# Will this change to a Trainium2 kernel pass its check?

The kernel runs 3 model parts in a row (electra, cnx2, lstm) on the 8 cores of one Trainium2 chip. It is written with Tile and Bass and kept as a source tree under src/, which a build step joins into one file. The check builds it, runs it in the instruction-level simulator with the race detector on, and compares the outputs with a reference. The source before the change passes.

## The change

~~~diff
--- a/src/cnx2/conv.py
+++ b/src/cnx2/conv.py
@@ -27,6 +27,7 @@
     copied = [(act, act(nc.scalar.activation(half("c_u", 0), us[0], Act.Copy)))]
     pe.hold(nc.vector, conved[1])
     copied.append((dve, dve(nc.vector.tensor_copy(out=half("c_u", 1), in_=us[1]))))
+    spin(env, s, (1, 0), 1)
     total = s.take((2, 1))[:, PAD:PAD + OWN]
     for h in range(2):
         copied[h][0].hold(nc.tensor, copied[h][1])
--- a/src/cnx2/layer.py
+++ b/src/cnx2/layer.py
@@ -1,7 +1,6 @@
 from src.cnx2 import conv, ffn, finish, prepare, response
 from src.common.exchange import Mail
 from src.common.pe import spin
-from src.electra import leave
 def run(env, s, loads):
     h_mail, a_mail, y_mail = ([Mail(env, f"c_{n}{h}", renew=h == 1) for h in range(2)] for n in "hay")
     z_mail = Mail(env, "c_z", renew=True)
@@ -18,18 +17,15 @@
         if b == 0:
             prepare.diagonals(env, s, 1, 2, 5)
         load(h_mail[1])
-        spin(env, s, (1, 0), (13, 16)[b])
-        if b == 1:
-            s.need(env.nc.gpsimd, "c_hall1")
-            leave.share(env, s)
+        spin(env, s, (1, 0), (13, 20)[b])
         ffn.up(env, s, b)
         response.share(env, s, b, z_mail)
         ffn.down(env, s, b, 0, a_mail, {1: lambda: response.weigh(env, s)})
         ffn.down(env, s, b, 1, y_mail, {})
         finish.add(env, s)
         response.factor(env, s)
+        load(y_mail[1])
         if b == 0:
-            load(y_mail[1])
             prepare.diagonals(env, s, 1, 5, 7)
         spin(env, s, (2, 0), 4)
         finish.add_weighed(env, s, b == 1)
--- a/src/electra/ffn.py
+++ b/src/electra/ffn.py
@@ -1,7 +1,7 @@
 from concourse import mybir
 from concourse.alu_op_type import AluOpType as Op
 from src.common import tables
-from src.common.pe import transpose
+from src.common.pe import spin, transpose
 from src.electra.config import D, KEEP
 from src.electra.rows import normalize
 Act = mybir.ActivationFunctionType
@@ -17,6 +17,7 @@
         ps = s.take(bank)[:, 0:KEEP]
         dve.hold(nc.tensor, marks[k])
         m = pe(transpose(env, ps, a["e_nx"][:, 128 * k:128 * k + 128], ident[0:KEEP, 0:KEEP]))
+        spin(env, s, (2, 0), 1 if k < 3 else 3)
         if k % 2:
             pe.hold(nc.scalar, m)
             evac.append((act, act(nc.scalar.activation(a["e_nT"][:, k, :], ps, Act.Identity, bias=col[:, 4 + k:5 + k], scale=col[:, k:k + 1]))))
--- a/src/electra/leave.py
+++ b/src/electra/leave.py
@@ -1,7 +1,7 @@
 from concourse import mybir
 from concourse.alu_op_type import AluOpType as Op
 from src.common.exchange import Mail
-from src.common.pe import transpose
+from src.common.pe import spin, transpose
 from src.electra.config import A_ROWS, B_ROWS, HALO, KEEP, WIN
 Act = mybir.ActivationFunctionType
 def turn(env, s, marks):
@@ -11,6 +11,7 @@
         ps = s.take(bank)[:, 0:WIN]
         dve.hold(nc.tensor, marks[k])
         m = pe(transpose(env, ps, a["e_nx"][0:WIN, 128 * k:128 * k + 128], ident[0:WIN, 0:WIN]))
+        spin(env, s, (2, 0), 1 if k < 3 else 5)
         if k % 2:
             pe.hold(nc.scalar, m)
             s.give(bank, act, act(nc.scalar.activation(xb[:, k, :], ps, Act.Identity, bias=col[:, 12 + k:13 + k], scale=col[:, 8 + k:9 + k])))
--- a/src/lstm/layer.py
+++ b/src/lstm/layer.py
@@ -2,6 +2,7 @@
 from src.common import tables
 from src.common.exchange import Mail
 from src.common.pe import spin
+from src.electra import leave
 from src.lstm import prepare, rows
 from src.lstm.config import GROUP, SLOTS, STEPS
 from src.lstm.post import Post
@@ -61,6 +62,8 @@
         rec.bias(i + 1)
         rec.gates_x(i + 1, range(0, 8))
     rec.share(i)
+    if i == 3:
+        leave.share(env, s)
     for name in names:
         if name.split(".")[1] in SENDS and not name.endswith("share_out"):
             stage(posts, name)
--- a/src/schedule.py
+++ b/src/schedule.py
@@ -27,12 +27,11 @@
         thin = lambda queue, a, b: lloads.w_back(env, queue)[a:b]
         w0, w1 = (cloads.weights(env, b) for b in range(2))
         electra.run(env, s, cloads.small(env, 0),
-                    lambda: w0[0:1] + thin("sp", 0, 18) + w0[1:] + lloads.initial(env),
+                    lambda: w0 + thin("sp", 0, 18) + lloads.initial(env),
                     lambda i: ((lloads.state(env), cloads.small(env, 1)), (thin("pool", 18, 32),))[i])
         w_in, mlp = lloads.w_in(env), lloads.mlp(env)
         wo, up, md = mlp[0:8], mlp[8:12], mlp[12:15]
-        pauses = [w1[0:1] + w_in[0:3], w1[1:] + w_in[3:6], w_in[6:8], lloads.mlp_small(env) + wo[0:2] + up[0:1], wo[2:4] + up[1:2],
-                  wo[4:6] + up[2:3], wo[6:8] + up[3:4], md[0:1], [], md[1:2], md[2:3]]
+        pauses = [w1[0:1], w1[1:] + w_in[0:6], w_in[6:8], up + lloads.mlp_small(env), wo[0:4], wo[4:8], md[0:1], [], md[1:2], [], md[2:3]]
         cnx2.run(env, s, pauses)
         posts = lstm.run(env, s, pauses)
         banks = [b[:] for b in env.arena.banks]
~~~

## Review

The change moves leave.share from src/cnx2/layer.py into src/lstm/layer.py, adds spin bursts, and reorders loads in src/schedule.py. What does src/schedule.py look like in full?

~~~text
$ cat -n src/schedule.py | sed -n '1,70p'
1	from src.cnx2 import layer as cnx2
2	from src.cnx2 import loads as cloads
3	from src.common import columns, constants, exchange
4	from src.common.lines import section
5	from src.common.map import place
6	from src.electra import layer as electra
7	from src.electra import leave
8	from src.electra import loads as eloads
9	from src.lstm import layer as lstm
10	from src.lstm import loads as lloads
11	from src.lstm import rows as lrows
12	def start(env, s):
13	    nc, groups = env.nc, env.stream.issue_groups
14	    x, small = eloads.first(env)
15	    env.stream.issue(s, x)
16	    env.read_core_index("sp")
17	    groups(s, nc.scalar, small[0:2], small[2:3], small[3:])
18	    constants.build(env, s, 3072)
19	    exchange.hello(env, s)
20	    env.read_core_index("pool")
21	    groups(s, nc.gpsimd, eloads.residual(env), eloads.rows(env), columns.loads(env, "e_stage", eloads.vectors(env)))
22	def run(env):
23	    place(env.arena)
24	    constants.identity(env)
25	    with section(env, "main") as s:
26	        start(env, s)
27	        thin = lambda queue, a, b: lloads.w_back(env, queue)[a:b]
28	        w0, w1 = (cloads.weights(env, b) for b in range(2))
29	        electra.run(env, s, cloads.small(env, 0),
30	                    lambda: w0[0:1] + thin("sp", 0, 18) + w0[1:] + lloads.initial(env),
31	                    lambda i: ((lloads.state(env), cloads.small(env, 1)), (thin("pool", 18, 32),))[i])
32	        w_in, mlp = lloads.w_in(env), lloads.mlp(env)
33	        wo, up, md = mlp[0:8], mlp[8:12], mlp[12:15]
34	        pauses = [w1[0:1] + w_in[0:3], w1[1:] + w_in[3:6], w_in[6:8], lloads.mlp_small(env) + wo[0:2] + up[0:1], wo[2:4] + up[1:2],
35	                  wo[4:6] + up[2:3], wo[6:8] + up[3:4], md[0:1], [], md[1:2], md[2:3]]
36	        cnx2.run(env, s, pauses)
37	        posts = lstm.run(env, s, pauses)
38	        banks = [b[:] for b in env.arena.banks]
39	        for line in (s.pe, s.act, s.dve):
40	            s.done(line, line.n, *banks)
41	    leave.store(env)
42	    lrows.store(env)
43	    for p in posts:
44	        p.store()
~~~

The lines so far did not show the bodies of leave.turn, leave.share and leave.store. Which tiles, banks and queues does src/electra/leave.py use?

~~~text
$ cat -n src/electra/leave.py | sed -n '1,80p'
1	from concourse import mybir
2	from concourse.alu_op_type import AluOpType as Op
3	from src.common.exchange import Mail
4	from src.common.pe import transpose
5	from src.electra.config import A_ROWS, B_ROWS, HALO, KEEP, WIN
6	Act = mybir.ActivationFunctionType
7	def turn(env, s, marks):
8	    nc, a, ident, col, pe, act, dve, xb = env.nc, env.arena, env.arena["ident"], env.arena["col_a"], s.pe, s.act, s.dve, env.arena["c_xb"]
9	    for k in range(4):
10	        bank = (1 + k // 2, k % 2)
11	        ps = s.take(bank)[:, 0:WIN]
12	        dve.hold(nc.tensor, marks[k])
13	        m = pe(transpose(env, ps, a["e_nx"][0:WIN, 128 * k:128 * k + 128], ident[0:WIN, 0:WIN]))
14	        if k % 2:
15	            pe.hold(nc.scalar, m)
16	            s.give(bank, act, act(nc.scalar.activation(xb[:, k, :], ps, Act.Identity, bias=col[:, 12 + k:13 + k], scale=col[:, 8 + k:9 + k])))
17	        else:
18	            pe.hold(nc.vector, m)
19	            s.give(bank, dve, dve(nc.vector.tensor_scalar(out=xb[:, k, :], in0=ps, scalar1=col[:, 8 + k:9 + k], scalar2=col[:, 12 + k:13 + k], op0=Op.mult, op1=Op.add)))
20	    act.hold(nc.vector, act.n)
21	    dve.hold(nc.vector, dve.n)
22	    s.need(nc.vector, "edge")
23	    for i, edge in enumerate((slice(0, HALO), slice(WIN - HALO, WIN))):
24	        dve(nc.vector.tensor_scalar(out=xb[:, 0:4, edge], in0=xb[:, 0:4, edge], scalar1=a["edge"][:, i:i + 1], scalar2=None, op0=Op.mult))
25	    s.note("c_xb", (dve, dve.n))
26	    s.done(pe, pe.n, "e_nx")
27	    s.done(act, act.n, "col_a")
28	    s.done(dve, dve.n, "col_a")
29	def share(env, s):
30	    a, mail = env.arena, Mail(env, "e_y0")
31	    s.need(env.nc.gpsimd, "e_y0")
32	    mail.send(env, a["e_y0all"][:], a["e_y0"][:], "repeat", "R p f -> S p R f")
33	    mail.close(s, ["e_y0all"], ["e_y0"])
34	def store(env):
35	    nc, a, y = env.nc, env.arena, env.outs[0]
36	    al = a["e_y0all"]
37	    nc.sync.dma_start(out=y[256:640, :].rearrange("(r p) d -> p r d", p=B_ROWS), in_=al[HALO:HALO + B_ROWS, :, :])
38	    nc.sync.dma_start(out=y[0:256, :].rearrange("(r p) d -> p r d", p=A_ROWS), in_=al[WIN:KEEP, :, :])
~~~

Hazards to settle: the life of e_y0 and e_y0all, PSUM banks overwritten by the new spins. The import line in src/schedule.py names src/common/lines.py. What do Section.done, give, take and need do there?

~~~text
$ cat -n src/common/lines.py | sed -n '1,60p'
1	from contextlib import contextmanager
2	class Line:
3	    def __init__(self, tc, name, step=1, fresh=False):
4	        self.sem, self.step, self.n, self.name = tc.alloc_semaphore(name, fresh=fresh), step, 0, name
5	    def __call__(self, inst):
6	        inst.then_inc(self.sem, self.step)
7	        self.n += self.step
8	        return self.n
9	    def hold(self, engine, mark):
10	        engine.wait_ge(self.sem, mark)
11	class Section:
12	    def __init__(self, env, done):
13	        self.env, self.done_at, self.board, self.credit = env, done, {}, {}
14	        self.pe, self.act, self.dve, self.pool = env.lines
15	    def done(self, line, mark, *names):
16	        whole = [self.env.arena[n][:] if isinstance(n, str) else self.env.arena.pair_of(n) for n in names]
17	        self.done_at.setdefault((line.sem, mark), []).extend(whole)
18	    def close_lines(self):
19	        for line in (*self.env.lines, *self.env.transfers):
20	            if line.n:
21	                self.done_at.setdefault((line.sem, line.n), [])
22	    def note(self, name, *marks):
23	        self.board[name] = marks
24	    def need(self, engine, *names):
25	        for name in names:
26	            for line, mark in self.board[name]:
27	                line.hold(engine, mark)
28	    def meet(self, *engines):
29	        for engine in engines:
30	            for line in self.env.lines:
31	                line.hold(engine, line.n)
32	    def give(self, bank, line, mark):
33	        self.credit[bank] = (line, mark)
34	    def take(self, bank):
35	        if bank in self.credit:
36	            line, mark = self.credit.pop(bank)
37	            line.hold(self.env.nc.tensor, mark)
38	        return self.env.arena.banks[bank[0]][:, bank[1], :]
39	@contextmanager
40	def section(env, name):
41	    done = {}
42	    with env.tc.tile_critical(name=name, done=done):
43	        sec = Section(env, done)
44	        yield sec
45	        sec.close_lines()
~~~

The import lines name src/common/pe.py as the home of spin, which no print has shown yet. Which bank slot does spin write, which operands does it read, and what does it wait for?

~~~text
$ cat -n src/common/pe.py | sed -n '1,50p'
1	def zero(env, bank):
2	    a = env.arena
3	    return env.nc.tensor.matmul(bank, lhsT=a["ones"][:], rhs=a["zeros"][:], start=True, stop=True)
4	def spin(env, s, bank, n):
5	    ps = s.take(bank)
6	    for _ in range(n):
7	        zero(env, ps)
8	def transpose(env, out, src, ident):
9	    return env.nc.tensor.matmul(out, lhsT=src, rhs=ident, start=True, stop=True)
~~~

The import line in src/schedule.py names src/common/map.py as the place of the memory map. Where do e_y0 and e_y0all lie, and who shares their bytes?

~~~text
$ cat -n src/common/map.py | sed -n '1,80p'
1	from src.cnx2 import plan as cnx2
2	from src.common import constants
3	from src.common.arena import TOTAL
4	from src.electra import plan as electra
5	from src.lstm import plan as lstm
6	def place(a):
7	    small = a.stack(0, constants.PLAN + cnx2.CONSTS + cnx2.SHARED + lstm.CONSTS)
8	    weights = a.stack(small, electra.WEIGHTS)
9	    assert a.stack(small, lstm.MLP + lstm.POST_ROWS) <= weights
10	    kept = a.stack(weights, electra.KEPT + cnx2.MAIL + cnx2.KEPT)
11	    state = a.stack(kept, lstm.STATE)
12	    bridge = a.stack(state, electra.CONSTS + electra.BRIDGE)
13	    work = max(a.stack(bridge, electra.FRONT), a.stack(bridge, electra.BACK), a.stack(state, cnx2.WORK))
14	    cweights = a.stack(work, cnx2.WEIGHTS)
15	    assert a.stack(work, lstm.POST) <= cweights
16	    end = a.stack(cweights, lstm.RECUR + lstm.STORED)
17	    assert end <= TOTAL
~~~

The map line stacks electra.KEPT, electra.CONSTS, electra.BRIDGE, electra.FRONT and electra.BACK at named places. In which of these lists do e_y0, e_y0all, e_nx and e_nT stand?

~~~text
$ cat -n src/electra/plan.py | sed -n '1,70p'
1	from src.common.arena import BF16, F32
2	from src.electra.config import D, E, HEADS, KEEP
3	WEIGHTS = [
4	    ("e_wqk", (128, 4, 128), BF16), ("e_wv", (128, 4, 64), BF16), ("e_wo", (64, HEADS, D), BF16),
5	    ("e_wup", (128, 4, 2048), BF16), ("e_wdown", (128, 16, D), BF16),
6	    ("e_brow", (128, 2048), BF16),
7	]
8	CONSTS = [
9	    ("e_bqk", (128, 1), BF16), ("e_bqk32", (128, 1), F32), ("e_bv", (64, 1), BF16), ("e_bv32", (64, 1), F32),
10	    ("e_vec", (KEEP, 6, D), BF16),
11	    ("e_res", (KEEP, D), BF16), ("e_stage", (16, 128), BF16), ("col_a", (128, 16), F32),
12	]
13	BRIDGE = [
14	    ("e_mixT", (64, 648), BF16), ("e_mixR", (64, HEADS, KEEP), BF16), ("e_x1", (KEEP, D), F32), ("e_bias", (KEEP, D), F32), ("e_mv", (KEEP, 8), F32),
15	]
16	FRONT = [
17	    ("e_x", (128, 5, D), BF16), ("e_xT", (128, 4, 640), BF16), ("e_qT", (64, 640), BF16), ("e_kT", (64, 640), BF16),
18	    ("e_v", (128, 5, E), BF16), ("e_p", (128, 2, 640), BF16), ("e_pT", (128, 2, 5, 128), BF16), ("e_max", (128, 8), F32), ("e_sum", (128, 8), F32),
19	]
20	BACK = [
21	    ("e_t", (KEEP, D), F32), ("e_stats", (KEEP, 24), F32), ("e_nx", (KEEP, D), BF16),
22	    ("e_nT", (128, 4, KEEP), BF16), ("e_hid", (128, 16, KEEP), BF16),
23	]
24	KEPT = [("e_y0", (KEEP, D), BF16), ("e_y0all", (KEEP, HEADS, D), BF16)]
~~~

Both takes and gives of the PSUM bank slots decide the spin hazards. Where in src are slots taken, given or spun, and with which bank numbers?

~~~text
$ grep -rnE 'take\(|give\(|spin\(|bank = |banks\[' src
src/electra/layer.py:14:    spin(env, s, (2, 0), 8)
src/electra/layer.py:16:    spin(env, s, (2, 0), 6)
src/electra/layer.py:23:    spin(env, s, (2, 0), 8)
src/electra/rows.py:26:        s.give((0, h), dve, m)
src/electra/rows.py:38:        ps = s.take((0, half))[0:KEEP, 0:HALF]
src/electra/leave.py:10:        bank = (1 + k // 2, k % 2)
src/electra/leave.py:11:        ps = s.take(bank)[:, 0:WIN]
src/electra/leave.py:16:            s.give(bank, act, act(nc.scalar.activation(xb[:, k, :], ps, Act.Identity, bias=col[:, 12 + k:13 + k], scale=col[:, 8 + k:9 + k])))
src/electra/leave.py:19:            s.give(bank, dve, dve(nc.vector.tensor_scalar(out=xb[:, k, :], in0=ps, scalar1=col[:, 8 + k:9 + k], scalar2=col[:, 12 + k:13 + k], op0=Op.mult, op1=Op.add)))
src/electra/ffn.py:16:        bank = (1 + k // 2, k % 2)
src/electra/ffn.py:17:        ps = s.take(bank)[:, 0:KEEP]
src/electra/ffn.py:26:        s.give(bank, *evac[k])
src/electra/ffn.py:34:        bank = s.take(BANKS[g])
src/electra/ffn.py:45:        s.give(BANKS[g], act, done[g])
src/electra/ffn.py:56:        ps = s.take((0, half))[0:KEEP, 0:HALF]
src/electra/attend.py:20:            ps = s.take((n % 2, i))
src/electra/attend.py:25:        peaked[n] = dve(nc.vector.tensor_reduce(out=a["e_max"][:, n:n + 1], in_=a.banks[n % 2][:, :, 0:320], axis=mybir.AxisListType.XY, op=Op.max, negate=True))
src/electra/attend.py:30:        expd[n] = act(nc.scalar.activation(a["e_p"][:, n % 2, :].rearrange("p (i c) -> p i c", i=2), a.banks[n % 2][:, :, 0:320], Act.Exp,
src/electra/attend.py:33:            s.give((n % 2, i), act, expd[n])
src/electra/attend.py:40:        p, pt, bank = a["e_p"][:, n % 2, :], a["e_pT"][:, n % 2, :, :], (2, n % 2)
src/electra/attend.py:41:        ps = s.take(bank)
src/electra/attend.py:50:        s.give(bank, act, copied[n])
src/electra/attend.py:52:        pt, t, bank = a["e_pT"][:, n % 2, :, :], ORDER[n], (3, n % 2)
src/electra/attend.py:53:        mx = s.take(bank)[0:64, 0:128]
src/electra/attend.py:61:        s.give(bank, dve, kept[n])
src/electra/qkv.py:13:        bank = (t % 2, t // 2 % 2)
src/electra/qkv.py:14:        ps = s.take(bank)
src/electra/qkv.py:25:        s.give(bank, *copied[t])
src/electra/qkv.py:29:        qk, v = a.banks[2][:, t // 4, 128 * (t % 4):128 * (t % 4) + 128], a.banks[3][:, 0, 64 * t:64 * t + 64]
src/electra/qkv.py:38:        m = dve(nc.vector.tensor_scalar(out=a["e_qT"][:, cols], in0=a.banks[2][0:64, i, 0:width], scalar1=a["e_bqk32"][0:64, :], scalar2=0.125, op0=Op.add, op1=Op.mult))
src/electra/qkv.py:40:        s.give((2, i), act, act(nc.scalar.activation(a["e_kT"][:, cols], a.banks[2][64:128, i, 0:width], Act.Identity, bias=a["e_bqk32"][64:128, :])))
src/electra/qkv.py:57:    m = dve(nc.vector.tensor_copy(out=a["e_v"][:], in_=a.banks[3][:, 0, 0:320].rearrange("p (t e) -> p t e", t=TILES)))
src/electra/qkv.py:58:    s.give((3, 0), dve, m)
src/cnx2/layer.py:21:        spin(env, s, (1, 0), (13, 16)[b])
src/cnx2/layer.py:34:        spin(env, s, (2, 0), 4)
src/cnx2/response.py:26:    bank, den = s.take((0, 0))[:, PAD:PAD + 24], a["c_den"]
src/cnx2/response.py:33:    s.give((0, 0), dve, m)
src/cnx2/conv.py:13:        ps = s.take((0, h))[:, PAD:PAD + HALF]
src/cnx2/conv.py:24:    us = [a.banks[0][:, h, PAD:PAD + HALF].rearrange("p (k t) -> p k t", k=HK) for h in range(2)]
src/cnx2/conv.py:30:    total = s.take((2, 1))[:, PAD:PAD + OWN]
(89 lines in all)
~~~

The grep showed k=2 taking slot (2, 0) at src/electra/leave.py lines 10-11 and src/electra/ffn.py lines 16-17, the very slot of the new spins in ffn.py and leave.py; spin writes it with no pe count. In ffn.py, does anything keep such a write behind the evacuation of k=2?

~~~text
$ cat -n src/electra/ffn.py | sed -n '1,65p'
1	from concourse import mybir
2	from concourse.alu_op_type import AluOpType as Op
3	from src.common import tables
4	from src.common.pe import transpose
5	from src.electra.config import D, KEEP
6	from src.electra.rows import normalize
7	Act = mybir.ActivationFunctionType
8	HALF = D // 2
9	GROUP = 4
10	BANKS = ((3, 0), (3, 1), (1, 0), (1, 1))
11	def up(env, s, marks, beside):
12	    nc, a, ident, col, pe, act, dve = env.nc, env.arena, env.arena["ident"], env.arena["col_a"], s.pe, s.act, s.dve
13	    evac = []
14	    s.need(nc.scalar, "col_a")
15	    for k in range(4):
16	        bank = (1 + k // 2, k % 2)
17	        ps = s.take(bank)[:, 0:KEEP]
18	        dve.hold(nc.tensor, marks[k])
19	        m = pe(transpose(env, ps, a["e_nx"][:, 128 * k:128 * k + 128], ident[0:KEEP, 0:KEEP]))
20	        if k % 2:
21	            pe.hold(nc.scalar, m)
22	            evac.append((act, act(nc.scalar.activation(a["e_nT"][:, k, :], ps, Act.Identity, bias=col[:, 4 + k:5 + k], scale=col[:, k:k + 1]))))
23	        else:
24	            pe.hold(nc.vector, m)
25	            evac.append((dve, dve(nc.vector.tensor_scalar(out=a["e_nT"][:, k, :], in0=ps, scalar1=col[:, k:k + 1], scalar2=col[:, 4 + k:5 + k], op0=Op.mult, op1=Op.add))))
26	        s.give(bank, *evac[k])
27	    tables.warm(env, s, Act.Gelu_apprx_tanh)
28	    beside()
29	    for line, m in evac:
30	        line.hold(nc.tensor, m)
31	    env.stream.hold(nc.tensor, "e_brow")
32	    done = []
33	    for g in range(4):
34	        bank = s.take(BANKS[g])
35	        env.stream.hold(nc.tensor, "e_wup", first=g + 1)
36	        for i in range(GROUP):
37	            m, ps = GROUP * g + i, bank[:, 128 * i:128 * i + KEEP]
38	            nc.tensor.matmul(ps, lhsT=a["e_brow"][:, 128 * m:128 * m + 128], rhs=a["ones"][:, 0:KEEP], start=True, stop=False)
39	            for k in range(4):
40	                mm = nc.tensor.matmul(ps, lhsT=a["e_wup"][:, k, 128 * m:128 * m + 128], rhs=a["e_nT"][:, k, :], start=False, stop=k == 3)
41	        mark = pe(mm)
42	        pe.hold(nc.scalar, mark)
43	        src = bank.rearrange("p (i c) -> p i c", i=GROUP)[:, :, 0:KEEP]
44	        done.append(act(nc.scalar.activation(a["e_hid"][:, GROUP * g:GROUP * g + GROUP, :], src, Act.Gelu_apprx_tanh)))
45	        s.give(BANKS[g], act, done[g])
46	    tables.warm(env, s, Act.Sqrt)
47	    s.done(pe, pe.n, "e_wup", "e_brow", "e_nT")
48	    s.done(act, act.n, "e_nT")
49	    s.done(dve, dve.n, "e_nT")
50	    return done
51	def down(env, s, hid):
52	    nc, a, vec, pe, pool = env.nc, env.arena, env.arena["e_vec"], s.pe, s.pool
53	    parts = []
54	    for half in range(2):
55	        env.stream.hold(nc.tensor, "e_wdown", first=half + 1)
56	        ps = s.take((0, half))[0:KEEP, 0:HALF]
57	        for k in range(16):
58	            if half == 0 and k % GROUP == 0:
59	                s.act.hold(nc.tensor, hid[k // GROUP])
60	            mm = nc.tensor.matmul(ps, lhsT=a["e_hid"][:, k, :], rhs=a["e_wdown"][:, k, HALF * half:HALF * half + HALF], start=k == 0, stop=k == 15)
61	        parts.append((ps, pe(mm)))
62	    s.note("e_weights_free", (pe, pe.n))
63	    marks = normalize(env, s, parts, "e_x1")
64	    s.dve.hold(nc.gpsimd, marks[-1])
65	    m = pool(nc.gpsimd.tensor_tensor(out=a["e_y0"][:], in0=a["e_nx"][:], in1=vec[:, 4, :], op=Op.mult))
~~~

The lines did not yet show the callers of the two turns. In src/electra/layer.py, in what order do ffn, leave.turn and the existing (2, 0) spins run?

~~~text
$ cat -n src/electra/layer.py | sed -n '1,50p'
1	from src.cnx2 import prepare as cnx2
2	from src.common.pe import spin
3	from src.electra import attend, ffn, leave, loads, qkv, rows
4	from src.lstm import prepare as lstm
5	def run(env, s, small, behind_mix, by_pool):
6	    issue, groups = env.stream.issue, env.stream.issue_groups
7	    env.stream.hold(env.nc.sync, "e_wv")
8	    issue(s, loads.second(env) + small)
9	    qkv.run(env, s)
10	    attend.run(env, s)
11	    issue(s, loads.third(env) + behind_mix(), gate=s.board["e_mix_sent"][0])
12	    rows.between(env, s)
13	    groups(s, env.nc.gpsimd, *by_pool(0))
14	    spin(env, s, (2, 0), 8)
15	    marks = rows.mix_out(env, s)
16	    spin(env, s, (2, 0), 6)
17	    hid = ffn.up(env, s, marks, lambda: cnx2.diagonals(env, s, 0, 3, 7))
18	    cnx2.cols(env, s, 1, (2, 0))
19	    lstm.initial(env, s, (2, 1))
20	    groups(s, env.nc.gpsimd, *by_pool(1))
21	    cnx2.diagonals(env, s, 1, 0, 2)
22	    marks = ffn.down(env, s, hid)
23	    spin(env, s, (2, 0), 8)
24	    leave.turn(env, s, marks)
~~~

spin multiplies ones by zeros, whose shapes no print has shown. In src/common/constants.py, how wide is zeros, and does the product cover the columns that a transpose fills?

~~~text
$ cat -n src/common/constants.py | sed -n '1,45p'
1	from concourse import bass, masks
2	from src.common.arena import BF16, F32
3	PLAN = [
4	    ("ident", (128, 128), BF16), ("ones", (128, 128), BF16), ("mean32", (128, 128), F32), ("part", (128, 32), BF16), ("zeros", (128, 512), BF16),
5	    ("half", (128, 4), F32), ("eps5", (128, 1), F32), ("eps6", (128, 1), F32), ("tiny", (128, 1), F32), ("edge", (128, 2), F32), ("edges", (128, 9), F32), ("warm", (1, 32), F32), ("hello", (1, 8), F32),
6	]
7	def identity(env):
8	    masks.make_identity(env.nc, env.arena["ident"][:])
9	def build(env, s, hid):
10	    nc, a = env.nc, env.arena
11	    values = (("ones", 1.0), ("zeros", 0.0), ("part", 1 / 128), ("mean32", 1 / hid), ("eps5", 1e-5), ("eps6", 1e-6), ("tiny", 1e-30))
12	    for name, value in values:
13	        s.note(name, (s.dve, s.dve(nc.vector.memset(a[name][:], value))))
14	    s.dve(nc.vector.memset(a["half"][:, 0:2], -0.5))
15	    s.note("half", (s.dve, s.dve(nc.vector.memset(a["half"][:, 2:4], 0.5))))
16	    s.done(s.dve, s.dve.n, "half", "ones", "zeros", "part", "mean32", "eps5", "eps6", "tiny")
17	    nc.gpsimd.memset(a["edges"][:], 1.0)
18	    z = s.pool(nc.gpsimd.memset(a["e_brow"][:], 0.0))
19	    s.pool.hold(nc.gpsimd, z)
20	    nc.gpsimd.memset(a["edges"][:, 0:1], 0.0)
21	    z = s.pool(nc.gpsimd.memset(a["edges"][:, 8:9], 0.0))
22	    s.pool.hold(nc.gpsimd, z)
23	    s.note("edges", (s.pool, z))
24	def edge_masks(env, s):
25	    m = s.pool(env.nc.gpsimd.tensor_copy(out=env.arena["edge"][:], in_=env.arena["edges"][:, bass.ds(env.pid["pool"], 2)]))
26	    s.note("edge", (s.pool, m))
27	    s.done(s.pool, m, "edge", "edges")
~~~

The bank grep put cnx2 sums at (2, 1) and conv output at pair 0, while the new conv spin uses (1, 0). In src/cnx2/conv.py, where does the unread data sit at that point?

~~~text
$ cat -n src/cnx2/conv.py | sed -n '1,70p'
1	from concourse import mybir
2	from concourse.alu_op_type import AluOpType as Op
3	from src.cnx2.config import CH, HK, KT, OWN, PAD, TAPS
4	from src.common import tables
5	from src.common.pe import spin
6	from src.common.views import repeat
7	Act = mybir.ActivationFunctionType
8	HALF = HK * OWN
9	def conv(env, s, b, source):
10	    nc, a, out = env.nc, env.arena, []
11	    s.need(nc.tensor, "c_xb", f"c_diag{b}")
12	    for h in range(2):
13	        ps = s.take((0, h))[:, PAD:PAD + HALF]
14	        for i in range(HK):
15	            for j in range(TAPS):
16	                mm = nc.tensor.matmul(ps[:, OWN * i:OWN * i + OWN], lhsT=a[f"c_diag{b}"][:, KT * j + HK * h + i, :],
17	                                      rhs=a["c_xb"][:, source(HK * h + i), j:j + OWN], start=j == 0, stop=j == TAPS - 1)
18	        out.append(s.pe(mm))
19	    s.done(s.pe, s.pe.n, f"c_diag{b}", "c_xb")
20	    return out
21	def norm(env, s, conved):
22	    nc, a, pe, act, dve = env.nc, env.arena, s.pe, s.act, s.dve
23	    mean, std, rstd = a["c_mean"], a["c_std"], a["c_rstd"]
24	    us = [a.banks[0][:, h, PAD:PAD + HALF].rearrange("p (k t) -> p k t", k=HK) for h in range(2)]
25	    half = lambda name, h: a[name][:, HK * h:HK * h + HK, :]
26	    pe.hold(nc.scalar, conved[0])
27	    copied = [(act, act(nc.scalar.activation(half("c_u", 0), us[0], Act.Copy)))]
28	    pe.hold(nc.vector, conved[1])
29	    copied.append((dve, dve(nc.vector.tensor_copy(out=half("c_u", 1), in_=us[1]))))
30	    total = s.take((2, 1))[:, PAD:PAD + OWN]
31	    for h in range(2):
32	        copied[h][0].hold(nc.tensor, copied[h][1])
33	        for k in range(HK * h, HK * h + HK):
34	            mm = nc.tensor.matmul(total, lhsT=a["ones"][:], rhs=a["c_u"][:, k, :], start=k == 0, stop=k == KT - 1)
35	    m = pe(mm)
36	    spin(env, s, (1, 0), 2)
37	    pe.hold(nc.vector, m)
38	    m = dve(nc.vector.tensor_scalar(out=mean[:], in0=total, scalar1=1.0 / CH, scalar2=None, op0=Op.mult))
39	    s.give((2, 1), dve, m)
40	    dve.hold(nc.vector, m)
41	    squares = s.take((2, 0))[:, PAD:PAD + OWN]
42	    act.hold(nc.vector, copied[0][1])
43	    for h in range(2):
44	        m = dve(nc.vector.tensor_tensor(out=half("c_c", h), in0=us[h], in1=repeat(mean[:], HK), op=Op.subtract))
45	        s.give((0, h), dve, m)
46	        dve.hold(nc.scalar, m)
47	        m = act(nc.scalar.activation(half("c_sq", h), half("c_c", h), Act.Square))
48	        act.hold(nc.tensor, m)
49	        for k in range(HK * h, HK * h + HK):
50	            mm = nc.tensor.matmul(squares, lhsT=a["ones"][:], rhs=a["c_sq"][:, k, :], start=k == 0, stop=k == KT - 1)
51	    m = pe(mm)
52	    pe.hold(nc.scalar, m)
53	    m = act(nc.scalar.activation(std[:], squares, Act.Sqrt, scale=1.0 / CH, bias=a["eps6"][:]))
54	    s.give((2, 0), act, m)
55	    act.hold(nc.vector, m)
56	    m = dve(nc.vector.reciprocal(rstd[:], std[:]))
57	    dve.hold(nc.vector, m)
58	    for h in range(2):
59	        out = a[f"c_h{h}"][:].rearrange("p (k t) -> p k t", k=HK)
60	        s.note(f"c_h{h}", (dve, dve(nc.vector.tensor_tensor(out=out, in0=half("c_c", h), in1=repeat(rstd[:], HK), op=Op.mult))))
61	    tables.warm(env, s, Act.Gelu_apprx_tanh)
62	    s.done(pe, pe.n, "c_u", "c_sq")
63	    s.done(act, act.n, "c_u", "c_sq", "c_c", "c_std")
64	    s.done(dve, dve.n, "c_u", "c_mean", "c_c", "c_std", "c_rstd", "c_h0", "c_h1")
65	def share(env, s, mails):
66	    for h in range(2):
67	        s.need(env.nc.gpsimd, f"c_h{h}")
68	        m = mails[h].send(env, env.arena[f"c_hall{h}"][:], env.arena[f"c_h{h}"][:], "repeat", "R p f -> S p R f")
69	        s.note(f"c_hall{h}", (mails[h].arrived, m))
~~~

The lines read leave the k=2 spin in both turns without a wait.

## Verdict

1. The change adds spin(2, 0) after each transpose in src/electra/ffn.py (line 19) and leave.py (line 13), and moves leave.share to lstm step 3.
2. Both turns use bank = (1 + k // 2, k % 2), so k=2 transposes into (2, 0). take pops any credit there (lines.py 34-37); give comes after the evacuation is issued (ffn.py 26, leave.py 19).
3. Before, the PE wrote nothing more to (2, 0) until a later take that waited for that credit.
4. Now spin at k=2 takes (2, 0) with no credit, hence no wait, and zero (pe.py 3) writes the slot: zeros is 512 columns wide (constants.py 4), so it covers the transposed columns. The DVE tensor_scalar (ffn.py 25, leave.py 19) waits for the transpose count m, and nothing orders it with the spin. It may also read zeros. The spin at k=3 waits for the k=2 evacuation; those at k=0 and k=1 touch a slot whose transpose comes later on the PE.
5. e_y0 and e_y0all lie in electra.KEPT, which map.py places apart, so the later send likely holds.
6. Conv's spin uses (1, 0), while us sits in pair 0.
7. Heaviest: step 4, a data race in ffn.up first.

Forecast: data race.

## The check

~~~text
tile_stack_electra_cnx2_lstm.py: 41 modules, 1595 lines
E   concourse.bass_interp.WorkerRaceCondition: Worker process crashed during simulation: 5 (exit code 1)
E   Worker 5 raised bass_rust.PsumBankConflict: PSUM bank conflict (core 4): DVE READ(pair2) and the earlier PE WRITE(pair2) both use PSUM bank 4, partitions 0-31, and nothing orders them: the earlier instruction is PE instruction #158 and engine DVE is only synchronized with PE instructions through #157. Two engines may not access one 2048-byte PSUM bank within the same 32-partition quadrant at the same time, reads included and whether or not their bytes overlap (here partitions 0-127 on PE and 0-127 on DVE): the bank is one single-ported RAM per partition and the hardware does not arbitrate. On trn2 the NEFF runs to completion and NRT reports TRAINIUM_NC_ERROR_TYPE_PSUM_COLLISION (NRT_EXEC_COMPLETED_WITH_ERR, code 1004), a colliding read can return corrupted data and a colliding Activation or DVE write is mostly dropped; measured for every pairing of a PE write, an Activation read or write and a DVE read or write in one block, clean across quadrants and across banks. Order the two with a semaphore wait, or put them on different banks. (neuron-cc's scheduler fences such pairs, in a 
E   Prior Instruction I-717 :  PE Matmult out=[dt.float32@pair2_set:[[1024, 128], [1, 512]]] in=[dt.bfloat16@timed_kernel/zeros_100_set:[[512, 128], [1, 512]], dt.bfloat16@timed_kernel/ones_97_set:[[128, 128], [1, 128]]] start_tensor_calc=True stop_tensor_calc=True tile_size=(128, 128) tile_position=(0, 0)  layer=timed_kernel
E   Current Instruction I-719 : DVE TensorScalarPtr wait:S[pe]>=32 out=[dt.bfloat16@timed_kernel/e_nT_183_set+172:[[344, 128], [1, 86]]] in=[dt.float32@pair2_set:[[1024, 128], [1, 86]], dt.float32@timed_kernel/col_a_165_set+2:[[16, 128], [1, 1]], dt.float32@timed_kernel/col_a_165_set+6:[[16, 128], [1, 1]]] op0=AluOpType.mult reverse0=False op1=AluOpType.add reverse1=False apply_transpose=False is_tensor_scalar_addr=False is_scalar_tensor_tensor=False is_tensor_tensor_scan=False negate_second_output=False  update:S[dve]++1 layer=timed_kernel
E   Prior WRITE AP: PhysicalAccessPattern(ap=[[1024, 128], [1, 512]], offset=0, dtype=dt.float32, dynamic_ap_info=None, memref='pair2', memsetref='pair2_set', shape_register=None, bass_ap=None)
E   Current READ AP: PhysicalAccessPattern(ap=[[1024, 128], [1, 86]], offset=0, dtype=dt.float32, dynamic_ap_info=None, memref='pair2', memsetref='pair2_set', shape_register=None, bass_ap=None)
E   Prior Instruction Traceback:
E     File "test_sim_stack_electra_cnx2_lstm.py", line 1161, in test_tile_stack_electra_cnx2_lstm
E       _rtest()
E     File "test_sim_stack_electra_cnx2_lstm.py", line 867, in test_tile_stack_electra_cnx2_lstm
E       _ret = tile_stack_electra_cnx2_lstm_kernel(tc, ins, outs)
E     File "src/main.py:13, in tile_stack_electra_cnx2_lstm_kernel
E       schedule__run(common_env__Env(tc, ins, outs))
E     File "src/schedule.py:29, in schedule__run
E       electra_layer__run(env, s, cnx2_loads__small(env, 0),
E     File "src/electra/layer.py:17, in electra_layer__run
E       hid = electra_ffn__up(env, s, marks, lambda: cnx2_prepare__diagonals(env, s, 0, 3, 7))
E     File "src/electra/ffn.py:20, in electra_ffn__up
E       common_pe__spin(env, s, (2, 0), 1 if k < 3 else 3)
E     File "src/common/pe.py:7, in common_pe__spin
E       common_pe__zero(env, ps)
E     File "src/common/pe.py:3, in common_pe__zero
E       return env.nc.tensor.matmul(bank, lhsT=a["ones"][:], rhs=a["zeros"][:], start=True, stop=True)
E   Current Instruction Traceback:
E     File "test_sim_stack_electra_cnx2_lstm.py", line 1161, in test_tile_stack_electra_cnx2_lstm
E       _rtest()
E     File "test_sim_stack_electra_cnx2_lstm.py", line 867, in test_tile_stack_electra_cnx2_lstm
E       _ret = tile_stack_electra_cnx2_lstm_kernel(tc, ins, outs)
E     File "src/main.py:13, in tile_stack_electra_cnx2_lstm_kernel
E       schedule__run(common_env__Env(tc, ins, outs))
E     File "src/schedule.py:29, in schedule__run
E       electra_layer__run(env, s, cnx2_loads__small(env, 0),
E     File "src/electra/layer.py:17, in electra_layer__run
E       hid = electra_ffn__up(env, s, marks, lambda: cnx2_prepare__diagonals(env, s, 0, 3, 7))
E     File "src/electra/ffn.py:26, in electra_ffn__up
E       evac.append((dve, dve(nc.vector.tensor_scalar(out=a["e_nT"][:, k, :], in0=ps, scalar1=col[:, k:k + 1], scalar2=col[:, 4 + k:5 + k], op0=electra_ffn__Op.mult, op1=electra_ffn__Op.add))))
1 failed
~~~

## Finding the cause

The check named a PSUM conflict on pair2 from ffn.py line 20, the k=2 spin. A slot free during both turns is wanted, and (3, 0) is a candidate. Which src/common code takes, gives or reads slots?

~~~text
$ grep -rnE 'take\(|give\(|banks\[|def turn|def cols|def initial|turn\(env' src/common
src/common/lines.py:32:    def give(self, bank, line, mark):
src/common/lines.py:34:    def take(self, bank):
src/common/lines.py:38:        return self.env.arena.banks[bank[0]][:, bank[1], :]
src/common/columns.py:10:def turn(env, s, stage, rows, bank, f32, bf16=None):
src/common/columns.py:12:    ps = s.take(bank).bitcast(BF16)[:, 0:rows]
src/common/columns.py:19:    s.give(bank, s.dve, m)
src/common/columns.py:20:    s.done(s.pe, s.pe.n, stage, "ident", a.banks[bank[0]][:])
src/common/columns.py:21:    s.done(s.dve, m, f32, *([bf16] if bf16 else []), a.banks[bank[0]][:])
src/common/fold.py:3:    nc, ps = env.nc, s.take(bank)
src/common/fold.py:10:    s.give(bank, s.dve, m)
src/common/pe.py:5:    ps = s.take(bank)
~~~

The earlier grep showed (3, n % 2) taken and given in src/electra/attend.py at lines 52-61. Is the last reader of (3, 0) there the one whose count is given, so that a take waits for it?

~~~text
$ cat -n src/electra/attend.py | sed -n '36,85p'
36	        act.hold(nc.vector, expd[n])
37	        dve.hold(nc.vector, dve(nc.vector.reciprocal(total, total)))
38	        normed[n] = dve(nc.vector.tensor_scalar_mul(p, p, total))
39	    def turn(n):
40	        p, pt, bank = a["e_p"][:, n % 2, :], a["e_pT"][:, n % 2, :, :], (2, n % 2)
41	        ps = s.take(bank)
42	        dve.hold(nc.tensor, normed[n])
43	        for k in range(TILES):
44	            mm = nc.tensor.transpose(ps.bitcast(BF16)[:, 128 * k:128 * k + 128], p[:, 128 * k:128 * k + 128], ident[:])
45	        turned[n] = pe(mm)
46	        pe.hold(nc.scalar, turned[n])
47	        if n >= 2:
48	            pe.hold(nc.scalar, mixed[n - 2])
49	        copied[n] = act(nc.scalar.activation(pt, ps.bitcast(BF16)[:, 0:640].rearrange("p (k c) -> p k c", k=TILES), Act.Copy))
50	        s.give(bank, act, copied[n])
51	    def combine(n):
52	        pt, t, bank = a["e_pT"][:, n % 2, :, :], ORDER[n], (3, n % 2)
53	        mx = s.take(bank)[0:64, 0:128]
54	        act.hold(nc.tensor, copied[n])
55	        for k in range(TILES):
56	            mm = nc.tensor.matmul(mx, lhsT=a["e_v"][:, k, :], rhs=pt[:, k, :], start=k == 0, stop=k == TILES - 1)
57	        mixed[n] = pe(mm)
58	        pe.hold(nc.vector, mixed[n])
59	        at = HALO + 128 * (t - 2) if t >= 2 else A_AT + 128 * t
60	        kept[n] = dve(nc.vector.tensor_scalar(out=mix[:, at:at + 128], in0=mx, scalar1=a["e_bv32"][:], scalar2=None, op0=Op.add))
61	        s.give(bank, dve, kept[n])
62	    s.need(nc.tensor, "e_qk", "e_v")
63	    scores(0)
64	    scores(1)
65	    peak(0)
66	    soften(0)
67	    peak(1)
68	    for n in range(TILES + 1):
69	        if n + 1 < TILES:
70	            soften(n + 1)
71	        if n + 2 < TILES:
72	            scores(n + 2)
73	        if n < TILES:
74	            normalize(n)
75	            turn(n)
76	        if n + 2 < TILES:
77	            peak(n + 2)
78	        if n:
79	            combine(n - 1)
80	        if n == 3:
81	            dve.hold(nc.gpsimd, kept[2])
82	            pool.hold(nc.gpsimd, zeros)
83	            mail.send(env, a["e_mixR"][:, :, 0:WIN], windows(mix[:], 0, B_ROWS, 8, WIN), "rearrange", "R e S t -> S e R t")
84	    dve.hold(nc.gpsimd, kept[TILES - 1])
85	    b = mail.send(env, a["e_mixR"][:, :, WIN:KEEP], windows(mix[:], A_AT, A_ROWS, 8, A_ROWS), "rearrange", "R e S t -> S e R t")
~~~

The layer print showed rows.mix_out just ahead of ffn.up, without its bank use in full. In src/electra/rows.py, which slots are written and read there, and does any of it touch pair 3?

~~~text
$ cat -n src/electra/rows.py | sed -n '1,60p'
1	from concourse import mybir
2	from concourse.alu_op_type import AluOpType as Op
3	from src.cnx2 import prepare
4	from src.common import columns, norm
5	from src.common.constants import edge_masks
6	from src.electra.config import D, EPS, HEADS, KEEP
7	Act = mybir.ActivationFunctionType
8	HALF = D // 2
9	def between(env, s):
10	    nc, a, vec, x1, pool = env.nc, env.arena, env.arena["e_vec"], env.arena["e_x1"], s.pool
11	    columns.turn(env, s, "e_stage", 16, (0, 1), "col_a")
12	    edge_masks(env, s)
13	    env.stream.hold(nc.gpsimd, "e_res", "e_vec")
14	    s.note("e_x1", (pool, pool(nc.gpsimd.tensor_tensor(out=x1[:], in0=a["e_res"][:], in1=vec[:, 0, :], op=Op.add))))
15	    pool(nc.gpsimd.tensor_tensor(out=a["e_bias"][:], in0=vec[:, 2, :], in1=vec[:, 3, :], op=Op.add))
16	    s.done(pool, pool.n, "e_res", "e_bias")
17	    prepare.cols(env, s, 0, (0, 1))
18	    prepare.diagonals(env, s, 0, 0, 3)
19	def normalize(env, s, parts, residual):
20	    nc, a, t, nx, dve = env.nc, env.arena, env.arena["e_t"], env.arena["e_nx"], s.dve
21	    s.need(nc.vector, residual)
22	    for h in range(2):
23	        cols = slice(HALF * h, HALF * h + HALF)
24	        s.pe.hold(nc.vector, parts[h][1])
25	        m = dve(nc.vector.tensor_tensor(out=t[:, cols], in0=parts[h][0], in1=a["e_x1"][:, cols], op=Op.add))
26	        s.give((0, h), dve, m)
27	        dve.hold(nc.vector, m)
28	        norm.row_chunk_stats(env, s, a["e_stats"], h, t[:, cols])
29	    m = norm.row_scale(env, s, a["e_stats"], 2, a["e_mv"][:], EPS)
30	    dve.hold(nc.vector, m)
31	    return [norm.row_normal(env, s, nx[:, 128 * k:128 * k + 128], t[:, 128 * k:128 * k + 128], a["e_mv"]) for k in range(4)]
32	def mix_out(env, s):
33	    nc, a, vec, x1, pe, pool = env.nc, env.arena, env.arena["e_vec"], env.arena["e_x1"], s.pe, s.pool
34	    parts = []
35	    env.stream.hold(nc.tensor, "e_wo")
36	    s.need(nc.tensor, "e_mixR")
37	    for half in range(2):
38	        ps = s.take((0, half))[0:KEEP, 0:HALF]
39	        for h in range(HEADS):
40	            mm = nc.tensor.matmul(ps, lhsT=a["e_mixR"][:, h, :], rhs=a["e_wo"][:, h, HALF * half:HALF * half + HALF], start=h == 0, stop=h == HEADS - 1)
41	        parts.append((ps, pe(mm)))
42	    s.done(pe, pe.n, "e_mixR", "e_wo")
43	    marks = normalize(env, s, parts, "e_x1")
44	    s.dve.hold(nc.gpsimd, marks[-1])
45	    m = pool(nc.gpsimd.tensor_tensor(out=x1[:], in0=a["e_nx"][:], in1=vec[:, 1, :], op=Op.mult))
46	    pool.hold(nc.gpsimd, m)
47	    s.note("e_x1", (pool, pool(nc.gpsimd.tensor_tensor(out=x1[:], in0=x1[:], in1=a["e_bias"][:], op=Op.add))))
48	    return marks
~~~

The bank grep printed above breaks off at src/cnx2/conv.py line 30, so it does not show finish.py. In src/cnx2/finish.py, how is pair 3 taken?

~~~text
$ cat -n src/cnx2/finish.py | sed -n '1,60p'
1	from concourse.alu_op_type import AluOpType as Op
2	from src.cnx2.config import HALO, HK, OWN, PAD, WIN
3	from src.common.views import spread
4	PART = HK * WIN
5	def enter(env, s):
6	    nc, a, pool, xb = env.nc, env.arena, s.pool, env.arena["c_xb"]
7	    s.need(nc.gpsimd, "c_xb")
8	    pool(nc.gpsimd.tensor_copy(out=a["c_x"][:, 0:4, :], in_=xb[:, 0:4, :]))
9	    s.note("c_x", (pool, pool(nc.gpsimd.tensor_copy(out=a["c_x"][:, 4:6, :], in_=xb[:, 0:2, :]))))
10	def residual(env, s, b):
11	    nc, a, pool, x = env.nc, env.arena, s.pool, env.arena["c_x"]
12	    s.need(nc.gpsimd, "c_x", f"c_lsb{b}")
13	    m = pool(nc.gpsimd.tensor_tensor(out=x[:], in0=x[:], in1=spread(a[f"c_lsb{b}"][:], WIN), op=Op.add))
14	    pool.hold(nc.gpsimd, m)
15	    pool(nc.gpsimd.tensor_scalar(out=x[:, :, 0:HALO], in0=x[:, :, 0:HALO], scalar1=a["edge"][:, 0:1], scalar2=None, op0=Op.mult))
16	    s.note("c_x'", (pool, pool(nc.gpsimd.tensor_scalar(out=x[:, :, WIN - HALO:], in0=x[:, :, WIN - HALO:], scalar1=a["edge"][:, 1:2], scalar2=None, op0=Op.mult))))
17	    s.done(pool, pool.n, "c_x", "c_xb", f"c_lsb{b}", "edge")
18	def total(env, s, bank, i):
19	    a, ps = env.arena, s.take(bank)[:, PAD:PAD + PART]
20	    s.need(env.nc.tensor, f"c_recv{i}")
21	    for r in range(8):
22	        mm = env.nc.tensor.matmul(ps, lhsT=a["ident"][:], rhs=a["c_recv"][:, i, r, :], start=r == 0, stop=r == 7)
23	    s.pe.hold(env.nc.vector, s.pe(mm))
24	    return ps.rearrange("p (k t) -> p k t", k=HK)
25	def add(env, s):
26	    dve, x = s.dve, env.arena["c_x"]
27	    s.need(env.nc.vector, "c_x'")
28	    for h in range(2):
29	        ps, xs = total(env, s, (2, h), h), x[:, HK * h:HK * h + HK, :]
30	        m = dve(env.nc.vector.tensor_tensor(out=xs, in0=ps, in1=xs, op=Op.add))
31	        s.give((2, h), dve, m)
32	        s.note(f"c_x{h}", (dve, m))
33	def add_weighed(env, s, last):
34	    nc, a, dve, x, factor = env.nc, env.arena, s.dve, env.arena["c_x"], env.arena["c_den"][:, 1:2]
35	    plus = lambda out, ps, xs: dve(nc.vector.scalar_tensor_tensor(out=out, in0=ps, scalar=factor, in1=xs, op0=Op.mult, op1=Op.add))
36	    s.need(nc.vector, "c_factor", "c_x0", "c_x1")
37	    marks, parts, own = [], [], slice(HALO, HALO + OWN)
38	    for h in range(2):
39	        ps, xs = total(env, s, (3, h), 2 + h), x[:, HK * h:HK * h + HK, :]
40	        if last:
41	            marks.append(plus(a["c_y1"][:, h, :].rearrange("p (k t) -> p k t", k=HK), ps[:, :, own], xs[:, :, own]))
42	            s.give((3, h), dve, marks[h])
43	            s.note(f"c_y1{h}", (dve, marks[h]))
44	        else:
45	            marks.append(plus(a["c_xb"][:, HK * h:HK * h + HK, :], ps, xs))
46	            parts.append((ps, xs))
47	    if not last:
48	        s.note("c_xb", (dve, marks[1]))
49	    for h, (ps, xs) in enumerate(parts):
50	        m = plus(xs, ps, xs)
51	        s.give((3, h), dve, m)
52	        s.note("c_x", (dve, m))
53	    s.done(s.pe, s.pe.n, "ident", "c_recv")
54	    s.done(dve, dve.n, "c_x", "c_den", "c_y1" if last else "c_xb")
~~~

The electra layer calls cnx2.cols, cnx2.diagonals and lstm.initial between ffn.up and leave.turn. In src/cnx2/prepare.py, which slots do cols and diagonals use, and which engines?

~~~text
$ cat -n src/cnx2/prepare.py | sed -n '1,60p'
1	from concourse.alu_op_type import AluOpType as Op
2	from src.cnx2.config import COL, COLS, KT, MT
3	from src.common import columns, fold
4	from src.common.views import repeat, spread
5	def cols(env, s, b, bank):
6	    nc, a, col = env.nc, env.arena, env.arena[f"c_col{b}"]
7	    columns.turn(env, s, f"c_stage{b}", COLS, bank, f"c_col{b}", f"c_colb{b}")
8	    m = s.dve(nc.vector.tensor_tensor(out=a[f"c_lsb{b}"][:], in0=col[:, COL["ls"]:COL["ls"] + KT], in1=col[:, COL["b_down"]:COL["b_down"] + KT], op=Op.mult))
9	    s.note(f"c_lsb{b}", (s.dve, m))
10	    s.done(s.dve, m, f"c_lsb{b}")
11	def diagonals(env, s, b, first, last):
12	    nc, a, colb = env.nc, env.arena, env.arena[f"c_colb{b}"]
13	    for j in range(first, last):
14	        m = s.dve(nc.vector.tensor_tensor(out=a[f"c_diag{b}"][:, KT * j:KT * j + KT, :], in0=repeat(a["ident"][:], KT),
15	                                          in1=spread(colb[:, KT * j:KT * j + KT], 128), op=Op.mult))
16	    s.note(f"c_diag{b}", (s.dve, m))
17	    s.done(s.dve, m, f"c_diag{b}", f"c_colb{b}", "ident")
18	def fold_up(env, s, b):
19	    nc, a, col, w = env.nc, env.arena, env.arena[f"c_col{b}"], env.arena[f"c_wup{b}"]
20	    env.stream.hold(nc.tensor, f"c_wup{b}")
21	    s.need(nc.tensor, f"c_colb{b}")
22	    fold.bias(env, s, w, KT, MT, a[f"c_colb{b}"][:, COL["b"]:COL["b"] + KT], col[:, COL["b_up"]:COL["b_up"] + MT], a[f"c_bup{b}"][:], (3, 1))
23	    m = fold.gain(env, s, w, col[:, COL["g"]:COL["g"] + KT], range(KT))
24	    s.note(f"c_wup{b}", (s.dve, m))
25	    s.done(s.pe, s.pe.n, f"c_colb{b}")
26	    s.done(s.dve, m, f"c_wup{b}", f"c_bup{b}", f"c_col{b}")
~~~

The electra layer hands lstm.initial the slot (2, 1) before leave.turn. In src/lstm/prepare.py, does initial keep to that slot, and is (3, 0) left alone?

~~~text
$ cat -n src/lstm/prepare.py | sed -n '1,45p'
1	from src.common import columns, fold
2	from src.common.arena import BF16
3	from src.lstm.config import BATCH, SLOTS, V, weight_slot
4	def initial(env, s, bank):
5	    nc, a = env.nc, env.arena
6	    env.stream.hold(nc.gpsimd, "l_h0")
7	    h0 = a["l_h0p"][:].rearrange("b (s c) -> b s c", s=SLOTS)
8	    m = s.pool(nc.gpsimd.tensor_copy(out=h0.rearrange("b s (q r) -> b s q r", r=8), in_=a["l_h0"][:].rearrange("b (r s q) -> b s q r", r=8, q=16)))
9	    s.done(s.pool, m, "l_h0", "l_h0p")
10	    ps = s.take(bank).bitcast(BF16)
11	    s.pool.hold(nc.tensor, m)
12	    for c in range(SLOTS):
13	        mm = nc.tensor.transpose(ps[:, BATCH * c:BATCH * c + BATCH], h0[:, weight_slot(c), :], a["ident"][0:BATCH, 0:BATCH])
14	    m = s.pe(mm)
15	    s.pe.hold(nc.vector, m)
16	    m2 = s.dve(nc.vector.tensor_copy(out=a["l_hT"][:, 0, :], in_=ps[:, 0:SLOTS * BATCH]))
17	    s.give(bank, s.dve, m2)
18	    env.stream.hold(nc.vector, "l_c0")
19	    last = s.dve(nc.vector.tensor_copy(out=a["l_gc"][:, V:2 * V], in_=a["l_c0"][:]))
20	    s.note("l_start", (s.dve, last))
21	    s.done(s.pe, m, "l_h0p")
22	    s.done(s.dve, last, "l_c0")
23	def mlp_bias(env, s):
24	    nc, a, col = env.nc, env.arena, env.arena["l_col"]
25	    columns.turn(env, s, "l_stage", 27, (3, 1), "l_col", "l_colb")
26	    env.stream.hold(nc.tensor, "l_wmup")
27	    s.need(nc.tensor, "l_colb")
28	    m = fold.bias(env, s, a["l_wmup"], SLOTS, 3, a["l_colb"][:, 12:24], col[:, 24:27], a["l_bmup"][:], (3, 1))
29	    s.note("l_bmup", (s.dve, m))
30	    s.done(s.pe, s.pe.n, "l_colb")
31	def mlp_gain(env, s, ks):
32	    m = fold.gain(env, s, env.arena["l_wmup"], env.arena["l_col"], ks)
33	    s.note("l_wmup", (s.dve, m))
34	    s.done(s.dve, m, "l_wmup", "l_col")
~~~

The prints showed that fold_up and mlp_bias name slot (3, 1), initial and cols use the handed slot, and attend gives (3, 0) with the count of its DVE reader; both turns use pairs 1 and 2. Does the kernel pass with the two new bursts moved to (3, 0)?

The message names a PSUM bank conflict: DVE reads pair2 with PE awaited through #157, while PE instruction #158, the zeros matmul of spin (ffn.py line 20), writes the same bank. In ffn.up, k=2 gives bank (2, 0), so the transpose at line 19 fills the very slot that the new spin then takes. take at line 17 had popped any credit and give at line 27 comes only after the tensor_scalar at line 26, so spin at line 20 waits for nothing. The DVE waits for m, the transpose's count, which the spin does not raise. The change's spin line in ffn.py set it off; its twin in leave.py holds the same fault. Slot (3, 0) has no reader in flight there: its last readers' counts are given at attend.py line 61 and ffn.py line 46.

~~~diff
--- a/src/electra/ffn.py
+++ b/src/electra/ffn.py
@@ -17,7 +17,7 @@
         ps = s.take(bank)[:, 0:KEEP]
         dve.hold(nc.tensor, marks[k])
         m = pe(transpose(env, ps, a["e_nx"][:, 128 * k:128 * k + 128], ident[0:KEEP, 0:KEEP]))
-        spin(env, s, (2, 0), 1 if k < 3 else 3)
+        spin(env, s, (3, 0), 1 if k < 3 else 3)
         if k % 2:
             pe.hold(nc.scalar, m)
             evac.append((act, act(nc.scalar.activation(a["e_nT"][:, k, :], ps, Act.Identity, bias=col[:, 4 + k:5 + k], scale=col[:, k:k + 1]))))
--- a/src/electra/leave.py
+++ b/src/electra/leave.py
@@ -11,7 +11,7 @@
         ps = s.take(bank)[:, 0:WIN]
         dve.hold(nc.tensor, marks[k])
         m = pe(transpose(env, ps, a["e_nx"][0:WIN, 128 * k:128 * k + 128], ident[0:WIN, 0:WIN]))
-        spin(env, s, (2, 0), 1 if k < 3 else 5)
+        spin(env, s, (3, 0), 1 if k < 3 else 5)
         if k % 2:
             pe.hold(nc.scalar, m)
             s.give(bank, act, act(nc.scalar.activation(xb[:, k, :], ps, Act.Identity, bias=col[:, 12 + k:13 + k], scale=col[:, 8 + k:9 + k])))
~~~

The conflict on pair2 should go in both turns, since the zeros then land in (3, 0), whose readers are awaited by take. The kernel likely passes; the moved leave.share and the reordered loads have not been run past this point, so a second fault is possible.

~~~text
tile_stack_electra_cnx2_lstm.py: 41 modules, 1595 lines
Relative error of output 0 in the simulator: 4.167e-03
Relative error of output 1 in the simulator: 5.071e-03
Relative error of output 2 in the simulator: 5.989e-03
1 passed
~~~

The fix was run again with one part left out at a time (lines of the changed kernel):
- src/electra/ffn.py:20: needed; without it: E   concourse.bass_interp.WorkerRaceCondition: Worker process crashed during simulation: 1 (exit code 1), 2 (exit code 1), 3 (exit code 1), 4 (exit code 1), 7 (exit code 1), 8 (exit code 1)
- src/electra/leave.py:14: needed; without it: E   concourse.bass_interp.WorkerRaceCondition: Worker process crashed during simulation: 1 (exit code 1), 2 (exit code 1), 3 (exit code 1), 4 (exit code 1), 5 (exit code 1), 6 (exit code 1), 7 (exit c

## Why

The change fails because spin in electra's ffn.up (src/electra/ffn.py line 20) takes slot (2, 0) at k=2, the slot that the transpose before it fills. No credit stands for that slot then, since give comes only after the DVE evacuation is issued; so the zeros matmul waits for nothing, while the DVE waits on pe only for the transpose. The check reported a PsumBankConflict on pair2 between that matmul, PE #158, and that DVE read. With both bursts moved to (3, 0), the kernel passed. Leaving out either edit, in ffn.py or leave.py, brought WorkerRaceCondition back; those printed results do not name the conflicting instructions.

To carry away: in these runs, a burst into the slot of a transpose whose DVE reader's count had not yet been given failed, and bursts into (3, 0), whose last reader's count had been given, held.

Read before the verdict: src/schedule.py:1-70, src/electra/leave.py:1-80, src/common/lines.py:1-60, src/common/pe.py:1-50, src/common/map.py:1-80, src/electra/plan.py:1-70, src/electra/ffn.py:1-65, src/electra/layer.py:1-50, src/common/constants.py:1-45, src/cnx2/conv.py:1-70.
